# Will this change to a Trainium2 kernel pass its check?

The kernel runs 4 model parts in a row (aimv2, gmlpb, mamba370, rnnt) on the 8 cores of one Trainium2 chip. It is written with Tile and Bass and kept as a source tree under src/, which a build step joins into one file. The check builds it, runs it in the instruction-level simulator with the race detector on, and compares the outputs with a reference. The source before the change passes.

## The change

~~~diff
--- a/src/common/consts.py
+++ b/src/common/consts.py
@@ -9,6 +9,7 @@
     "row": (CONST + 1920, [1, 512], BF16),
     "eps": (CONST + 2944, [128, 1], F32),
     "fold": (CONST + 2976, [128, 128], F32),
+    "fold4": (CONST + 4672, [128, 128], F32),
 }
 def build(k):
     g = k.nc.gpsimd
@@ -19,10 +20,11 @@
         t = k[n][:]
         g.memset(t, 0.0)
         g.affine_select(out=t, in_=t, compare_op=ALU.not_equal, fill=1.0, base=0, pattern=[[-1, 128]], channel_multiplier=1)
-    t = k["fold"][:]
-    g.memset(t, 0.0)
-    for shift in (0, 64, -64):
-        g.affine_select(out=t, in_=t, compare_op=ALU.not_equal, fill=1.0, base=shift, pattern=[[-1, 128]], channel_multiplier=1)
+    for n, step, fill in (("fold", 64, 1.0), ("fold4", 32, 0.25)):
+        t = k[n][:]
+        g.memset(t, 0.0)
+        for shift in range(step - 128, 128, step):
+            g.affine_select(out=t, in_=t, compare_op=ALU.not_equal, fill=fill, base=shift, pattern=[[-1, 128]], channel_multiplier=1)
     t = k["causal"][:]
     g.memset(t, 1.0)
     g.affine_select(out=t, in_=t, compare_op=ALU.is_ge, fill=0.0, base=0, pattern=[[1, 128]], channel_multiplier=-1)
--- a/src/common/exchange.py
+++ b/src/common/exchange.py
@@ -2,8 +2,10 @@
     with k.tc.collective(replica_groups=[list(range(8))], shared_outs=[m[0] for m in moves], sems=len(moves)) as cc:
         counts = []
         for sem, (out, src, pattern) in zip(cc.sems, moves):
+            pattern, *sizes = pattern.split(";")
             how = "rearrange" if "S" in pattern.split("->")[0] else "repeat"
-            counts.append(cc.remote_dma_broadcast_einops(out, src, remote_sem=sem, **{how: pattern}))
+            sizes = {name: int(n) for name, n in (s.split("=") for s in sizes)}
+            counts.append(cc.remote_dma_broadcast_einops(out, src, remote_sem=sem, sizes=sizes or None, **{how: pattern}))
         for sem, count, (out, _, _) in zip(cc.sems, counts, moves):
             cc.wait_inc(sem, count, acquire=[out])
 
--- a/src/common/outputs.py
+++ b/src/common/outputs.py
@@ -11,6 +11,14 @@
         start(out=out[480:512, :].rearrange("(c r) f -> c r f", c=8), in_=g[:, A:AB, :])
     if rows >= ABC:
         start(out=out[512:768, :].rearrange("(c r) f -> c r f", c=8), in_=g[:, AB:ABC, :])
+def gather_halves(k, y3):
+    out = [k.nc.dram_tensor(f"y3_{h}", [CORES, 32, 512], BF16) for h in range(2)]
+    exchange.send(k, *[(g[:], y3[:, h, :], "R (j t) f -> S R t (j f);j=4") for h, g in enumerate(out)])
+    return out
+def store_halves(k, out, halves):
+    for h, g in enumerate(halves):
+        rows = out[240 * h:240 * h + 240, :].rearrange("(i c j) f -> c i (j f)", c=CORES, j=SEQ)
+        k.nc.sync.dma_start(out=rows, in_=g[:, 0:30, :].rearrange("c (i j) f -> c i (j f)", j=SEQ))
 def store_last(k, out, g):
     for n in range(2):
         k.nc.sync.dma_start(out=out[768:1280, 512 * n:512 * n + 512].rearrange("(c r) f -> c r f", c=8), in_=g[:, D * n:D * n + D, :])
--- a/src/mamba370/own.py
+++ b/src/mamba370/own.py
@@ -1,6 +1,7 @@
-from src.common.dims import AB, ALU
+from src.common.dims import AB, ACT, ALU
 from src.common.flips import flip, flip_out
 from src.common.norms import rstd
+from src.common.section import finished
 from src.common.vectors import column
 from src.mamba370.config import INNER
 def norm_in(k, ready, bank):
@@ -13,13 +14,12 @@
     view, c = flip(k, bank, k["hn"][:], AB, 4)
     return flip_out(k, k["send4"][:], view, c)
 def gains_out(k):
-    nc, dve = k.nc, k.dve
-    m = k["recv5"][:].rearrange("p c f l -> p (c f) l")
-    gained = dve(nc.vector.tensor_tensor(k["mg"][:], m, column(k, "mamba370_g_o", 16).unsqueeze(2).to_broadcast([128, 16, AB]), ALU.mult))
-    return gained, dve(nc.vector.tensor_tensor(k["sq"][:], m, m, ALU.mult))
+    nc, m, g = k.nc, k["recv5"][:].rearrange("p c f l -> p (c f) l"), column(k, "mamba370_g_o", 16)
+    gained = [k.dve(nc.vector.tensor_tensor(k["mg"][:, q:q + 8], m[:, q:q + 8], g[:, q:q + 8].unsqueeze(2).to_broadcast([128, 8, AB]), ALU.mult)) for q in (0, 8)]
+    return gained, k.act(nc.scalar.activation(k["sq"][:], m, ACT.Square))
 def sums(k, squared, bank):
     nc, pe, st = k.nc, k.pe, k["mstats"]
-    k.dve.hold(nc.tensor, squared)
+    k.act.hold(nc.tensor, squared)
     for q in range(16):
         last = nc.tensor.matmul(bank[0:AB, 0:1], k["sq"][:, q, :], k["ones"][:, 0:1], start=q == 0, stop=q == 15)
     c = pe(last)
@@ -28,14 +28,19 @@
     return rstd(k, st[0:AB, 5:6], st[0:AB, 4:5], [(k.dve, c)])
 def w_out(k, n, gained, scale, bank):
     nc, pe = k.nc, k.pe
-    k.dve.hold(nc.tensor, gained)
     for q in range(16):
-        k.stream.ready(nc.tensor, f"mwo{n}{q // 8}")
+        if q % 8 == 0:
+            k.dve.hold(nc.tensor, gained[q // 8])
+            k.stream.ready(nc.tensor, f"mwo{n}{q // 8}")
         last = nc.tensor.matmul(bank[0:AB, :], k["mg"][:, q, :], k[f"mwo{n}{q // 8}"][:, q % 8, :], start=q == 0, stop=q == 15)
-    c = pe(last)
-    for h in range(2):
-        k.stream.release(f"mwo{n}{h}", pe, c)
-    pe.hold(nc.vector, c)
-    k.act.hold(nc.vector, scale)
-    return k.dve(nc.vector.scalar_tensor_tensor(k["y2"][:, 512 * n:512 * n + 512], bank[0:AB, :], k["mstats"][0:AB, 5:6], k["y1"][0:AB, :], ALU.mult, ALU.add))
+        if q == 15:
+            c = pe(last)
+            for h in range(2):
+                k.stream.release(f"mwo{n}{h}", pe, c)
+            pe.hold(nc.vector, c)
+            scale()
+            c = k.dve(nc.vector.scalar_tensor_tensor(k["y2"][:, 512 * n:512 * n + 512], bank[0:AB, :], k["mstats"][0:AB, 5:6], k["y1"][0:AB, :], ALU.mult, ALU.add))
+            finished(k, "y2", (k.dve, c))
+        if q % 2:
+            yield
 
--- a/src/rnnt/drive.py
+++ b/src/rnnt/drive.py
@@ -11,7 +11,7 @@
         k.stream.ready(nc.tensor, "rin0", "rin1")
         for kt in range(4):
             nc.tensor.matmul(ps[0:A, :], xT[:, kt, :], k[f"rin{kt // 2}"][:, kt % 2, gate, :], start=kt == 0, stop=False)
-        c = pe(nc.tensor.matmul(ps[0:A, :], k["ones"][0:1, 0:A], k["rrow"][0:1, 512 * gate:512 * gate + 512], start=False, stop=True))
+        c = pe(nc.tensor.matmul(ps[0:A, :], k["ones"][0:1, 0:A], k["rrow"][:, 512 * gate:512 * gate + 512], start=False, stop=True))
         if i == 1:
             pe.hold(nc.vector, c)
             dve(nc.vector.tensor_copy(out[:, i, :], ps[0:A, :]))
--- a/src/rnnt/last.py
+++ b/src/rnnt/last.py
@@ -1,23 +1,32 @@
 from src.common.dims import SIGMOID, LN_EXP
+from src.common.feed import Feed
 from src.common.section import finished, section
 from src.mamba370 import own
 from src.rnnt.drive import drive
-from src.rnnt.loads import bias_rows
+from src.rnnt.loads import biases
 from src.rnnt.loop import loop
 from src.rnnt.mlp import mlp
 def last(k):
     nc = k.nc
     with section(k, "last"):
-        rows = bias_rows(k, k.io[2])
+        rows = biases(k, k.io[2])
+        padded = k.pool(nc.gpsimd.memset(k["trC"][:], 0.0))
         nc.scalar.preload_act_table_set(LN_EXP)
         gained, squared = own.gains_out(k)
+        first = Feed(own.w_out(k, 0, gained, lambda: k.act.hold(nc.vector, scale), k.bank[0]))
+        first.take(4)
         scale = own.sums(k, squared, k.bank[1])
         nc.scalar.preload_act_table_set(SIGMOID)
-        ready = own.w_out(k, 0, gained, scale, k.bank[0])
+        first.drain()
+        ready = k.dve.n
         k.io[2].hold(nc.tensor, rows)
         ready = drive(k, ready)
-        y2 = own.w_out(k, 1, gained, scale, k.bank[1])
-        finished(k, "y2", (k.dve, y2))
-        end = mlp(k, loop(k, ready))
+        k.io[2].hold(nc.vector, rows)
+        k.pool.hold(nc.vector, padded)
+        rest = Feed(own.w_out(k, 1, gained, lambda: None, k.bank[1]))
+        end = loop(k, ready, rest)
+        rest.drain()
+        nc.scalar.preload_act_table_set(LN_EXP)
+        end = mlp(k, end)
         finished(k, "y3", (k.dve, end))
 
--- a/src/rnnt/loads.py
+++ b/src/rnnt/loads.py
@@ -15,9 +15,11 @@
 DENSE = [("rwo", [128, 4, 512], _plain("rnnt_w_o", 0, 512, 0, 512))]
 DENSE += [(f"rup{h}", [128, 4, 1024], _plain("rnnt_w_mup", 1024 * h, 1024, 0, 512)) for h in range(2)]
 DENSE += [(f"rdn{h}", [128, 8, 512], _plain("rnnt_w_mdown", 0, 512, 1024 * h, 1024 * h + 1024)) for h in range(2)]
-def bias_rows(k, lane):
-    for i, n in enumerate(("b_in", "b_o", "b_mdown")):
-        b = k.ins[f"rnnt_{n}"].unsqueeze(0)
-        lane.dma(k.nc.sync.dma_start(out=k["rrow"][32 * i:32 * i + 1, 0:b.shape[1]], in_=b))
+def biases(k, lane):
+    start = k.nc.sync.dma_start
+    lane.dma(start(out=k["rrow"][:], in_=k.ins["rnnt_b_in"].unsqueeze(0)))
+    for t, name in (("bo", "rnnt_b_o"), ("bmd", "rnnt_b_mdown")):
+        for j in range(4):
+            lane.dma(start(out=k[t][32 * j:32 * j + 32, :], in_=k.ins[name][128 * j:128 * j + 128].partition_broadcast(32)))
     return lane.n
 
--- a/src/rnnt/loop.py
+++ b/src/rnnt/loop.py
@@ -13,12 +13,12 @@
 def drive_part(k, i):
     a, z = (k.bank[b] for b in BANKS[i % 2])
     for g in range(4):
-        nc_mm(k, a[32 * g:32 * g + 32, 128:384], k["sel"][0:A, i, :], k["drive"][:, 0:2, 128 * g:128 * g + 128], True)
+        mm(k, a[32 * g:32 * g + 32, 128:384], k["sel"][0:A, i, :], k["drive"][:, 0:2, 128 * g:128 * g + 128], True)
     for g in range(4):
-        nc_mm(k, z[32 * g:32 * g + 32, 0:128], k["sel"][0:A, i, :], k["drive"][:, 2, 128 * g:128 * g + 128], True)
-def nc_mm(k, out, lhsT, rhs, start, stop=False):
+        mm(k, z[32 * g:32 * g + 32, 0:128], k["sel"][0:A, i, :], k["drive"][:, 2, 128 * g:128 * g + 128], True)
+def mm(k, out, lhsT, rhs, start, stop=False):
     return k.nc.tensor.matmul(out, lhsT, rhs, start=start, stop=stop, skip_group_check=True)
-def loop(k, ready):
+def loop(k, ready, feed):
     nc, pe, act, dve = k.nc, k.pe, k.act, k.dve
     state = [k["state0"], k["state1"]]
     hb, rg, zg, ng, rn, rn2, zh, omz, nt = (k[n] for n in ("hb", "rg", "zg", "ng", "rn", "rn2", "zh", "omz", "nt"))
@@ -36,11 +36,12 @@
             for kt in range(4):
                 for g in range(4):
                     w = k[f"rback{kt // 2}"][:, kt % 2, gates, 128 * g:128 * g + 128]
-                    last = nc_mm(k, bank[32 * g:32 * g + 32, cols], k["trT"][:, i, 32 * kt:32 * kt + 32], w, False, kt == 3)
+                    last = mm(k, bank[32 * g:32 * g + 32, cols], k["trT"][:, i, 32 * kt:32 * kt + 32], w, False, kt == 3)
             pe.hold(nc.scalar, pe(last))
             act(nc.scalar.activation((rg if bank is a else zg)[:], bank[:, 128:256] if bank is a else bank[:, 0:128], ACT.Sigmoid))
         if i + 1 < STEPS:
             drive_part(k, i + 1)
+        feed.take()
         act.hold(nc.vector, act.n - 1)
         dve(nc.vector.tensor_tensor(rn[:], rg[:], a[:, 0:128], ALU.mult))
         dve.hold(nc.vector)
--- a/src/rnnt/mlp.py
+++ b/src/rnnt/mlp.py
@@ -1,37 +1,98 @@
-from src.common.dims import A, ACT, ALU
-from src.common.flips import flip, flip_out
-from src.common.norms import row_stats
+from src.common.dims import ACT, ALU, BF16
+from src.common.norms import rstd
 from src.common.vectors import column
+from src.rnnt.loop import mm
+HALF = 30
+def residual(k, h, ready):
+    k.dve.hold(k.nc.tensor, ready)
+    k.stream.ready(k.nc.tensor, "rwo")
+    for kt in range(-1, 4):
+        for j in range(4):
+            out, cols = k.bank[2 * h][32 * j:32 * j + 32, 0:128], slice(128 * j, 128 * j + 128)
+            if kt < 0:
+                last = mm(k, out, k["ident"][0:64, HALF * h:HALF * h + 32], k["y2"][:, cols], True)
+            else:
+                last = mm(k, out, k["trC"][:, kt, HALF * h:HALF * h + 32], k["rwo"][:, kt, cols], False, kt == 3)
+    return k.pe(last)
+def statistics(k, h, count):
+    nc, dve, x3, st = k.nc, k.dve, k["x3"], k["rstats"]
+    k.pe.hold(nc.vector, count)
+    dve(nc.vector.tensor_tensor(x3[:, h, :], k.bank[2 * h][:, 0:128], k["bo"][:], ALU.add))
+    dve.hold(nc.vector)
+    dve(nc.vector.bn_stats(st[:, 8 + 6 * h:14 + 6 * h], x3[:, h, :]))
+    dve.hold(nc.vector)
+    return dve(nc.vector.bn_aggr(st[:, 2 * h:2 * h + 2], st[:, 8 + 6 * h:14 + 6 * h]))
+def norm(k):
+    nc, pe, act, dve, st = k.nc, k.pe, k.act, k.dve, k["rstats"]
+    rows = st[:, 0:4].rearrange("p (h s) -> p s h", s=2)
+    mean, spread = st[:, 4:6], st[:, 6:8]
+    dve.hold(nc.tensor)
+    c = pe(nc.tensor.matmul(k.bank[1][:, 0:2], k["fold4"][:], rows[:, 0], start=True, stop=True))
+    pe.hold(nc.vector, c)
+    dve(nc.vector.tensor_copy(mean, k.bank[1][:, 0:2]))
+    dve.hold(nc.vector)
+    dve(nc.vector.tensor_tensor(spread, rows[:, 0], mean, ALU.subtract))
+    dve.hold(nc.vector)
+    dve(nc.vector.tensor_tensor(spread, spread, spread, ALU.mult))
+    dve.hold(nc.vector)
+    dve.hold(nc.tensor, dve(nc.vector.tensor_tensor(spread, spread, rows[:, 1], ALU.add)))
+    c = pe(nc.tensor.matmul(k.bank[1][:, 0:2], k["fold4"][:], spread, start=True, stop=True))
+    act.hold(nc.vector, rstd(k, st[:, 20:22], k.bank[1][:, 0:2], [(pe, c)]))
+    for h in range(2):
+        last = nc.vector.tensor_scalar(k["rhn"][:, h, :], k["x3"][:, h, :], st[:, 4 + h:5 + h], st[:, 20 + h:21 + h], ALU.subtract, ALU.mult)
+    dve.hold(nc.tensor, dve(last))
+    ps = k.bank[7][:].bitcast(BF16)
+    for h in range(2):
+        last = nc.tensor.transpose(ps[:, 128 * h:128 * h + 128], k["rhn"][:, h, :], k["ident"][:])
+    pe.hold(nc.vector, pe(last))
+    g, b = column(k, "rnnt_g_m", 4), column(k, "rnnt_b_m", 4)
+    view = ps[:, 0:256].rearrange("p (h j t) -> p j h t", h=2, j=4)
+    for j in range(4):
+        last = nc.vector.tensor_scalar(k["rhT"][:, j], view[:, j], g[:, j:j + 1], b[:, j:j + 1], ALU.mult, ALU.add)
+    return dve(last)
+def up(k, ready):
+    nc, pe, act, dve, bias = k.nc, k.pe, k.act, k.dve, column(k, "rnnt_b_mup", 16)
+    dve.hold(nc.tensor, ready)
+    k.stream.ready(nc.tensor, "rup0", "rup1", "rdn0", "rdn1")
+    done = []
+    for g in range(4):
+        bank = k.bank[2 + g]
+        for i in range(4):
+            f = 4 * g + i
+            for kt in range(4):
+                last = nc.tensor.matmul(bank[:, 64 * i:64 * i + 64], k[f"rup{f // 8}"][:, kt, 128 * (f % 8):128 * (f % 8) + 128], k["rhT"][:, kt], start=kt == 0, stop=kt == 3)
+        c = pe(last)
+        out = k["rhid"][:, 4 * g:4 * g + 4, :]
+        if g % 2:
+            pe.hold(nc.vector, c)
+            dve.hold(nc.vector)
+            dve(nc.vector.tensor_tensor(k["rtmp"][:], bank[:, 0:256].rearrange("p (i t) -> p i t", i=4), bias[:, 4 * g:4 * g + 4].unsqueeze(2).to_broadcast([128, 4, 64]), ALU.add))
+            dve.hold(nc.vector)
+            done.append((dve, dve(nc.vector.tensor_scalar(out, k["rtmp"][:], 0.0, None, ALU.max))))
+        else:
+            pe.hold(nc.scalar, c)
+            for i in range(4):
+                last = nc.scalar.activation(out[:, i], bank[:, 64 * i:64 * i + 64], ACT.Relu, bias=bias[:, 4 * g + i:4 * g + i + 1])
+            done.append((act, act(last)))
+    return done
+def down(k, done):
+    nc, pe, dve, bank = k.nc, k.pe, k.dve, k.bank[6]
+    dve(nc.vector.tensor_tensor(k["x3"][:], k["x3"][:], k["bmd"][:].unsqueeze(1).to_broadcast([128, 2, 128]), ALU.add))
+    for f in range(16):
+        lane, c = done[f // 4]
+        lane.hold(nc.tensor, c)
+        for h in range(2):
+            for j in range(4):
+                last = mm(k, bank[32 * j:32 * j + 32, 128 * h:128 * h + 128], k["rhid"][:, f, 32 * h:32 * h + 32], k[f"rdn{f // 8}"][:, f % 8, 128 * j:128 * j + 128],
+                          f == 0 and h == 0, f == 15 and h == 1)
+    c = pe(last)
+    for name in ("rwo", "rup0", "rup1", "rdn0", "rdn1"):
+        k.stream.release(name, pe, c)
+    pe.hold(nc.vector, c)
+    dve.hold(nc.vector)
+    return dve(nc.vector.tensor_tensor(k["y3"][:], bank[:, 0:256].rearrange("p (h f) -> p h f", h=2), k["x3"][:], ALU.add))
 def mlp(k, ready):
-    nc, pe, act, dve, one, row = k.nc, k.pe, k.act, k.dve, k["ones"], k["rrow"]
-    x3, hn, hT, hid, y3, st = (k[n] for n in ("x3", "rhn", "rhT", "rhid", "y3", "rstats"))
-    up = column(k, "rnnt_b_mup", 16)
-    dve.hold(nc.tensor, ready)
-    ps = k.bank[0]
-    k.stream.ready(nc.tensor, "rwo", "rup0", "rup1", "rdn0", "rdn1")
-    for kt in range(4):
-        nc.tensor.matmul(ps[0:A, :], k["trC"][:, kt, :], k["rwo"][:, kt, :], start=kt == 0, stop=False)
-    pe.hold(nc.vector, pe(nc.tensor.matmul(ps[0:A, :], one[32:33, 0:A], row[32:33, 0:512], start=False, stop=True)))
-    c = dve(nc.vector.tensor_tensor(x3[:], ps[0:A, :], k["y2"][0:A, 0:512], ALU.add))
-    act.hold(nc.vector, row_stats(k, st, x3, A, 1, [(dve, c)]))
-    c = dve(nc.vector.tensor_scalar(hn[:], x3[:], st[:, 0:1], st[:, 2:3], ALU.subtract, ALU.mult))
-    dve.hold(nc.tensor, c)
-    view, c = flip(k, k.bank[7], hn[:], A, 4)
-    dve.hold(nc.tensor, flip_out(k, hT[:], view, c, column(k, "rnnt_g_m", 8)))
-    free = {}
-    for f in range(16):
-        ps = k.bank[1 + f % 2]
-        act.hold(nc.tensor, free.get(f % 2, 0))
-        for kt in range(4):
-            last = nc.tensor.matmul(ps[:, 0:A], k[f"rup{f // 8}"][:, kt, 128 * (f % 8):128 * (f % 8) + 128], hT[:, kt, :], start=kt == 0, stop=kt == 3)
-        pe.hold(nc.scalar, pe(last))
-        free[f % 2] = act(nc.scalar.activation(hid[:, f, :], ps[:, 0:A], ACT.Relu, bias=up[:, f:f + 1]))
-    ps = k.bank[3]
-    for f in range(16):
-        act.hold(nc.tensor, act.n - 15 + f)
-        nc.tensor.matmul(ps[0:A, :], hid[:, f, :], k[f"rdn{f // 8}"][:, f % 8, :], start=f == 0, stop=False)
-    pe.hold(nc.vector, pe(nc.tensor.matmul(ps[0:A, :], one[64:65, 0:A], row[64:65, 0:512], start=False, stop=True)))
-    for name in ("rwo", "rup0", "rup1", "rdn0", "rdn1"):
-        k.stream.release(name, pe, pe.n)
-    return dve(nc.vector.tensor_tensor(y3[:], ps[0:A, :], x3[:], ALU.add))
+    for h in range(2):
+        statistics(k, h, residual(k, h, ready))
+    return down(k, up(k, norm(k)))
 
--- a/src/rnnt/plan.py
+++ b/src/rnnt/plan.py
@@ -2,7 +2,7 @@
 from src.common.dims import A, BF16, F32, STEPS
 from src.rnnt.config import DIM, GATES
 PLAN = {
-    "rrow": (W + 16896, [128, GATES], BF16),
+    "rrow": (W + 16896, [1, GATES], BF16),
     "rxT": (W, [128, 4, A], BF16),
     "drive": (W + 512, [A, 3, DIM], BF16),
     "trT": (W + 3584, [128, STEPS + 1, 128], BF16),
@@ -10,12 +10,15 @@
     "state1": (W + 29184, [128, 128], F32),
     "hb": (W + 29696, [128, 128], BF16),
     **{n: (W + 29952 + 512 * i, [128, 128], F32) for i, n in enumerate(("rg", "zg", "ng", "rn", "rn2", "zh", "omz", "nt"))},
-    "trC": (W + 34048, [128, 4, A], BF16),
-    "x3": (W + 34560, [A, DIM], F32),
-    "rhn": (W + 36608, [A, DIM], BF16),
-    "rhT": (W + 37632, [128, 4, A], BF16),
-    "rhid": (W + 38144, [128, 16, A], BF16),
-    "y3": (W + 42000 // 32 * 32, [A, DIM], BF16),
-    "rstats": (W + 40064, [A, 32], F32),
+    "trC": (W + 34048, [128, 4, 64], BF16),
+    "bo": (W + 19968, [128, 128], BF16),
+    "bmd": (W + 20224, [128, 128], BF16),
+    "x3": (W + 34560, [128, 2, 128], F32),
+    "rhn": (W + 35584, [128, 2, 128], BF16),
+    "rhT": (W + 36096, [128, 4, 64], BF16),
+    "rtmp": (W + 36608, [128, 4, 64], F32),
+    "rhid": (W + 37632, [128, 16, 64], BF16),
+    "y3": (W + 39680, [128, 2, 128], BF16),
+    "rstats": (W + 40192, [128, 24], F32),
 }
 
--- a/src/schedule.py
+++ b/src/schedule.py
@@ -2,7 +2,7 @@
 from src.aimv2.attention import attention
 from src.aimv2.dense import dense
 from src.common import consts, exchange, outputs, vectors
-from src.common.dims import A, AB, ABC
+from src.common.dims import AB, ABC
 from src.common.section import section
 from src.gmlpb import loads as gmlpb_loads
 from src.gmlpb.dense_out import dense_out
@@ -36,6 +36,5 @@
     outputs.store(k, outs[1], y1, ABC)
     y2, = outputs.gather(k, ("y2_all", k["y2"][:]))
     outputs.store(k, outs[2], y2, AB)
-    y3, = outputs.gather(k, ("y3_all", k["y3"][:]))
-    outputs.store(k, outs[3], y3, A)
+    outputs.store_halves(k, outs[3], outputs.gather_halves(k, k["y3"]))
 
~~~

## Review

The change moves the rnnt tail to a 128-partition layout and adds the constant fold4 at CONST + 4672. Which files of src hold the memory map and the feed?

~~~text
$ wc -l src/*
    1 src/NAME
   67 src/aimv2/attend.py
   77 src/aimv2/attention.py
   12 src/aimv2/config.py
   55 src/aimv2/dense.py
   26 src/aimv2/down.py
   42 src/aimv2/gate_up.py
   31 src/aimv2/loads.py
   62 src/aimv2/norm.py
   46 src/aimv2/plan.py
   54 src/aimv2/project.py
   39 src/aimv2/qkv.py
   37 src/aimv2/scores.py
  206 src/build.py
   19 src/common/arena.py
   31 src/common/consts.py
   10 src/common/dims.py
    8 src/common/exchange.py
   23 src/common/feed.py
   15 src/common/flips.py
   34 src/common/kit.py
   31 src/common/lanes.py
   17 src/common/norms.py
   16 src/common/outputs.py
   20 src/common/section.py
   40 src/common/stream.py
   45 src/common/vectors.py
    2 src/gmlpb/config.py
   76 src/gmlpb/dense_in.py
   26 src/gmlpb/dense_out.py
   34 src/gmlpb/loads.py
   23 src/gmlpb/plan.py
   30 src/gmlpb/position.py
   27 src/gmlpb/spatial.py
   26 src/main.py
    3 src/mamba370/config.py
   39 src/mamba370/link.py
   13 src/mamba370/loads.py
   55 src/mamba370/mix.py
   40 src/mamba370/own.py
   39 src/mamba370/plan.py
   66 src/mamba370/project.py
   46 src/mamba370/sequence.py
   23 src/mamba370/weights.py
    2 src/rnnt/config.py
   23 src/rnnt/drive.py
   22 src/rnnt/last.py
   22 src/rnnt/loads.py
   61 src/rnnt/loop.py
   36 src/rnnt/mlp.py
   20 src/rnnt/plan.py
   40 src/schedule.py
 1858 total
~~~

The listing shows src/common/arena.py, src/common/feed.py and a plan.py in each of the four parts. The constants end with fold at CONST + 2976, 512 bytes per partition, so up to CONST + 3488; fold4 would begin at CONST + 4672. Where do CONST, WORK and the next region begin in src/common/arena.py?

~~~text
$ cat -n src/common/arena.py | sed -n '1,19p'
1	from concourse import mybir
2	from src.common.dims import BF16, F32
3	KB = 1024
4	TOTAL = 206 * KB
5	CONST = 0
6	RECV = 6 * KB
7	WORK = 22 * KB
8	RING = 86 * KB
9	SLOT = 8 * KB
10	SLOTS = 14
11	EXTRA = RING + SLOT * SLOTS
12	class Arena:
13	    def __init__(self, nc):
14	        self.nc = nc
15	        self.slab = nc.alloc_sbuf_tensor("arena", [128, TOTAL], mybir.dt.uint8)
16	        self.base = 16512
17	        self.bank = [nc.alloc_psum_tensor(f"bank{b}", [128, 512], F32) for b in range(8)]
18	    def place(self, name, offset, shape, dtype=BF16):
19	        return self.nc.alloc_sbuf_tensor_at(name, list(shape), dtype, offset=self.base + offset)
~~~

RECV begins at 6144. At which offsets do the vectors of src/common/vectors.py lie, and does fold4 at CONST + 4672 share bytes with one of them?

~~~text
$ cat -n src/common/vectors.py | sed -n '1,45p'
1	import concourse.bass as bass
2	from src.common.arena import CONST
3	from src.common.dims import BF16, F32
4	from src.common.flips import flip, flip_out
5	FIRST = {"gmlpb_g_a0": 0, "gmlpb_b_a0": 4, "mamba370_g_a": 8, "mamba370_g_o": 16, "taps": 32, "rnnt_g_m": 48, "rnnt_b_m": 52, "rnnt_b_mup": 56}
6	ROWS = 72
7	PLAN = {
8	    "rows": (CONST + 3488, [ROWS, 128], BF16),
9	    "cols": (CONST + 3744, [128, ROWS], F32),
10	    "urows": (CONST + 4032, [16, 96], BF16),
11	    "ucols": (CONST + 4224, [96, 16], F32),
12	    "skip": (CONST + 4288, [128, 2], BF16),
13	    "hdt": (CONST + 4320, [4, 8], BF16),
14	    "hf": (CONST + 4352, [4, 8], F32),
15	    "h0": (CONST + 4384, [128, 128], BF16),
16	    "ghalf": (CONST + 4640, [128, 4], F32),
17	}
18	def column(k, name, n):
19	    return k["cols"][:, FIRST[name]:FIRST[name] + n]
20	def load(k, lane):
21	    nc, ins, rows = k.nc, k.ins, k["rows"]
22	    start, pid = nc.gpsimd.dma_start, nc.gpsimd.partition_id()
23	    for name, lo in FIRST.items():
24	        if name != "taps":
25	            src = ins[name].rearrange("(k p) -> k p", p=128)
26	            lane.dma(start(out=rows[lo:lo + src.shape[0], :], in_=src))
27	    taps, lo = ins["mamba370_taps"], FIRST["taps"]
28	    for f in range(2):
29	        lane.dma(start(out=rows[lo + 4 * f:lo + 4 * f + 4, :], in_=taps[:, bass.ds(pid * 256 + 128 * f, 128)]))
30	        lane.dma(start(out=rows[lo + 8 + 4 * f:lo + 12 + 4 * f, :], in_=taps[:, 2048 + 128 * f:2176 + 128 * f]))
31	    lane.dma(start(out=k["urows"][:], in_=ins["gmlpb_b_in0"][0:1536].rearrange("(u p) -> u p", p=96)))
32	    for h in range(4):
33	        out = k["skip"][64 * (h % 2):64 * (h % 2) + 64, h // 2:h // 2 + 1]
34	        lane.dma(start(out=out, in_=ins["mamba370_skip"][h:h + 1].partition_broadcast(64), allow_slow_non_contiguous=True))
35	    for i, n in enumerate(("dt_bias", "a_log")):
36	        lane.dma(start(out=k["hdt"][:, i:i + 1], in_=ins[f"mamba370_{n}"].unsqueeze(1), allow_slow_non_contiguous=True))
37	    for g in range(4):
38	        lane.dma(start(out=k["h0"][32 * g:32 * g + 6, :], in_=ins["rnnt_h0"][:, 128 * g:128 * g + 128]))
39	    return lane.n
40	def turn(k, banks):
41	    view, c = flip(k, banks[0], k["rows"], ROWS, 1)
42	    flip_out(k, k["cols"][:].unsqueeze(1), view, c)
43	    view, c = flip(k, banks[1], k["urows"], 16, 1, 96)
44	    flip_out(k, k["ucols"][:].unsqueeze(1), view, c)
45	    k.dve(k.nc.vector.tensor_copy(k["hf"][:, 0:1], k["hdt"][:, 0:1]))
~~~

fold4 is clear: ghalf ends at CONST + 4656, RECV begins at 6144. At which offsets in src/rnnt/plan.py do the tiles of the recurrent part lie before the change?

~~~text
$ cat -n src/rnnt/plan.py | sed -n '1,20p'
1	from src.common.arena import WORK as W
2	from src.common.dims import A, BF16, F32, STEPS
3	from src.rnnt.config import DIM, GATES
4	PLAN = {
5	    "rrow": (W + 16896, [128, GATES], BF16),
6	    "rxT": (W, [128, 4, A], BF16),
7	    "drive": (W + 512, [A, 3, DIM], BF16),
8	    "trT": (W + 3584, [128, STEPS + 1, 128], BF16),
9	    "state0": (W + 28672, [128, 128], F32),
10	    "state1": (W + 29184, [128, 128], F32),
11	    "hb": (W + 29696, [128, 128], BF16),
12	    **{n: (W + 29952 + 512 * i, [128, 128], F32) for i, n in enumerate(("rg", "zg", "ng", "rn", "rn2", "zh", "omz", "nt"))},
13	    "trC": (W + 34048, [128, 4, A], BF16),
14	    "x3": (W + 34560, [A, DIM], F32),
15	    "rhn": (W + 36608, [A, DIM], BF16),
16	    "rhT": (W + 37632, [128, 4, A], BF16),
17	    "rhid": (W + 38144, [128, 16, A], BF16),
18	    "y3": (W + 42000 // 32 * 32, [A, DIM], BF16),
19	    "rstats": (W + 40064, [A, 32], F32),
20	}
~~~

Where do y2, mg, sq, recv5 and mstats lie in src/mamba370/plan.py, and do they share bytes with the rnnt tiles that the change moves?

~~~text
$ cat -n src/mamba370/plan.py | sed -n '1,39p'
1	from src.common.arena import RECV
2	from src.common.arena import WORK as W
3	from src.common.dims import AB, BF16, CORES, F32
4	from src.mamba370.config import DIM, T
5	PLAN = {
6	    "wf": (W + 6144, [128, 4, 772], BF16),
7	    "dtap": (W + 41728, [128, 16, 128], BF16),
8	    "hn": (W + 16896, [AB, 512], BF16),
9	    "mjunk": (W + 17920, [AB, 512], BF16),
10	    "send4": (W + 18944, [128, 4, AB], BF16),
11	    "mstats": (W + 64896, [128, 8], F32),
12	    "recv4": (RECV + 8704, [128, CORES, 4, AB], BF16),
13	    "mhT": (W + 20480, [128, 4, T], BF16),
14	    "pre": (W + 24576, [128, 4, 516], BF16),
15	    "u": (W + 28704, [128, 4, T], BF16),
16	    "zs": (W + 32800, [128, 2, T], BF16),
17	    "xb": (W + 34848, [4, T], F32),
18	    "ab": (W + 36896, [4, T], F32),
19	    "dt": (W + 38944, [4, T], F32),
20	    "run": (W + 47872, [4, T], F32),
21	    "th0": (W + 49920, [128, T], BF16),
22	    "th1": (W + 50944, [128, T], BF16),
23	    "runc": (W + 51968, [128, 4, 4], F32),
24	    "dtc": (W + 52032, [128, 4, 4], F32),
25	    "vd": (W + 52096, [128, 4, 4, 64], BF16),
26	    "gtd": (W + 54144, [128, 4, 128], BF16),
27	    "gto": (W + 55168, [128, 768], BF16),
28	    "fdd": (W + 56704, [128, 4, 128], BF16),
29	    "fdo": (W + 57728, [128, 768], BF16),
30	    "dg": (W + 59264, [128, 4, 128], F32),
31	    **{f"ltd{i}": (W + 61312 + 1024 * i, [128, 4, 128], BF16) for i in range(2)},
32	    **{f"lto{i}": (W + (63360 if i == 0 else 4096), [128, 768], BF16) for i in range(2)},
33	    "mix": (W, [128, T], F32),
34	    "send5": (W + 2048, [128, CORES, 2, AB], BF16),
35	    "recv5": (RECV + 12800, [128, CORES, 2, AB], BF16),
36	    "mg": (W + 24576, [128, 16, AB], BF16),
37	    "sq": (W + 26624, [128, 16, AB], BF16),
38	    "y2": (W + 22528, [AB, DIM], BF16),
39	}
~~~

bo and bmd fill W + 19968 to 20480; y2 starts at 22528; mg ends at 26624, below state0 at 28672. The change now sends pieces of w_out through Feed and takes those of the second w_out inside the loop. In src/common/feed.py, how many steps does take make by default, and what do take and drain do when the generator has ended?

~~~text
$ cat -n src/common/feed.py | sed -n '1,23p'
1	class Feed:
2	    def __init__(self, *pieces):
3	        self.queue = list(pieces)
4	    def add(self, *pieces):
5	        self.queue += pieces
6	    def take(self, n=1):
7	        for i in range(n):
8	            while self.queue:
9	                try:
10	                    next(self.queue[0])
11	                    break
12	                except StopIteration:
13	                    self.queue.pop(0)
14	            else:
15	                return i
16	        return n
17	    def drain(self):
18	        while self.take():
19	            pass
20	def warm(k, bank, n, columns=512):
21	    for _ in range(n):
22	        last = k.nc.tensor.matmul(bank[:, 0:columns], k["ones"][:], k["ones"][:, 0:1].to_broadcast([128, columns]), start=True, stop=True)
23	    return k.pe(last)
~~~

The change alters src/rnnt/loop.py by feed.take after drive_part, while act.n - 1 and dve.hold follow. Which banks and lanes does the loop use, and which counts could the work of the feed shift?

~~~text
$ cat -n src/rnnt/loop.py | sed -n '1,61p'
1	from src.common.dims import A, ACT, ALU, BF16, SEQ, STEPS
2	BANKS = ((4, 5), (2, 3))
3	def turn(k, slot, src, ready):
4	    nc, pe, dve = k.nc, k.pe, k.dve
5	    dve.hold(nc.tensor, ready)
6	    pt = k.bank[6][:].bitcast(BF16)
7	    pe.hold(nc.vector, pe(nc.tensor.transpose(pt[:, 0:128], src, k["ident"][:])))
8	    c = dve(nc.vector.tensor_copy(k["trT"][:, slot, :], pt[:, 0:128]))
9	    if slot:
10	        view = pt[:, 0:128].rearrange("p (g b) -> p g b", g=4)[:, :, 0:SEQ]
11	        dve(nc.vector.tensor_copy(k["trC"][:, :, SEQ * (slot - 1):SEQ * slot], view))
12	    return c
13	def drive_part(k, i):
14	    a, z = (k.bank[b] for b in BANKS[i % 2])
15	    for g in range(4):
16	        nc_mm(k, a[32 * g:32 * g + 32, 128:384], k["sel"][0:A, i, :], k["drive"][:, 0:2, 128 * g:128 * g + 128], True)
17	    for g in range(4):
18	        nc_mm(k, z[32 * g:32 * g + 32, 0:128], k["sel"][0:A, i, :], k["drive"][:, 2, 128 * g:128 * g + 128], True)
19	def nc_mm(k, out, lhsT, rhs, start, stop=False):
20	    return k.nc.tensor.matmul(out, lhsT, rhs, start=start, stop=stop, skip_group_check=True)
21	def loop(k, ready):
22	    nc, pe, act, dve = k.nc, k.pe, k.act, k.dve
23	    state = [k["state0"], k["state1"]]
24	    hb, rg, zg, ng, rn, rn2, zh, omz, nt = (k[n] for n in ("hb", "rg", "zg", "ng", "rn", "rn2", "zh", "omz", "nt"))
25	    first = dve(nc.vector.tensor_copy(state[0][:], k["h0"][:]))
26	    flipped = turn(k, 0, k["h0"][:], first)
27	    for lane, c in ready:
28	        lane.hold(nc.tensor, c)
29	    k.stream.ready(nc.tensor, "rback0", "rback1")
30	    drive_part(k, 0)
31	    for i in range(STEPS):
32	        a, z = (k.bank[b] for b in BANKS[i % 2])
33	        old, new = state[i % 2], state[1 - i % 2]
34	        dve.hold(nc.tensor, flipped)
35	        for bank, cols, gates in ((a, slice(0, 256), slice(0, 2)), (z, slice(0, 128), 2)):
36	            for kt in range(4):
37	                for g in range(4):
38	                    w = k[f"rback{kt // 2}"][:, kt % 2, gates, 128 * g:128 * g + 128]
39	                    last = nc_mm(k, bank[32 * g:32 * g + 32, cols], k["trT"][:, i, 32 * kt:32 * kt + 32], w, False, kt == 3)
40	            pe.hold(nc.scalar, pe(last))
41	            act(nc.scalar.activation((rg if bank is a else zg)[:], bank[:, 128:256] if bank is a else bank[:, 0:128], ACT.Sigmoid))
42	        if i + 1 < STEPS:
43	            drive_part(k, i + 1)
44	        act.hold(nc.vector, act.n - 1)
45	        dve(nc.vector.tensor_tensor(rn[:], rg[:], a[:, 0:128], ALU.mult))
46	        dve.hold(nc.vector)
47	        dve.hold(nc.scalar, dve(nc.vector.tensor_tensor(rn2[:], rn[:], a[:, 256:384], ALU.add)))
48	        act.hold(nc.vector, act.n)
49	        act(nc.scalar.activation(ng[:], rn2[:], ACT.Tanh))
50	        dve(nc.vector.tensor_tensor(zh[:], zg[:], old[:], ALU.mult))
51	        dve(nc.vector.tensor_scalar(omz[:], zg[:], -1.0, 1.0, ALU.mult, ALU.add))
52	        act.hold(nc.vector)
53	        dve.hold(nc.vector)
54	        dve(nc.vector.tensor_tensor(nt[:], ng[:], omz[:], ALU.mult))
55	        dve.hold(nc.vector)
56	        c = dve(nc.vector.tensor_tensor(hb[:], nt[:], zh[:], ALU.add))
57	        dve(nc.vector.tensor_tensor(new[:], nt[:], zh[:], ALU.add))
58	        flipped = turn(k, i + 1, hb[:], c)
59	    for h in range(2):
60	        k.stream.release(f"rback{h}", pe, pe.n)
61	    return dve.n
~~~

Hazards: bank 1 reuse by the late w_out, y1 overwritten while still read, pool entering the section, start flags in bank 6, the exchange pattern. Which banks and waits does drive use in src/rnnt/drive.py?

~~~text
$ cat -n src/rnnt/drive.py | sed -n '1,23p'
1	from src.common.dims import A
2	from src.common.flips import flip, flip_out
3	def drive(k, ready):
4	    nc, pe, act, dve = k.nc, k.pe, k.act, k.dve
5	    xT, out = k["rxT"], k["drive"]
6	    dve.hold(nc.tensor, ready)
7	    view, c = flip(k, k.bank[7], k["y2"][0:A, 0:512], A, 4)
8	    dve.hold(nc.tensor, flip_out(k, xT[:], view, c))
9	    for i, gate in enumerate((0, 2, 1)):
10	        ps = k.bank[2 + i]
11	        k.stream.ready(nc.tensor, "rin0", "rin1")
12	        for kt in range(4):
13	            nc.tensor.matmul(ps[0:A, :], xT[:, kt, :], k[f"rin{kt // 2}"][:, kt % 2, gate, :], start=kt == 0, stop=False)
14	        c = pe(nc.tensor.matmul(ps[0:A, :], k["ones"][0:1, 0:A], k["rrow"][0:1, 512 * gate:512 * gate + 512], start=False, stop=True))
15	        if i == 1:
16	            pe.hold(nc.vector, c)
17	            dve(nc.vector.tensor_copy(out[:, i, :], ps[0:A, :]))
18	        else:
19	            pe.hold(nc.scalar, c)
20	            act(nc.scalar.copy(out[:, i, :], ps[0:A, :]))
21	    for h in range(2):
22	        k.stream.release(f"rin{h}", pe, c)
23	    return [(dve, dve.n), (act, act.n)]
~~~

drive holds the count ready on the tensor engine, uses banks 7 and 2 to 4, and copies the middle one on vector. In src/mamba370/own.py, which engine reads bank 1 in sums, and what orders it before w_out writes bank 1 again?

~~~text
$ cat -n src/mamba370/own.py | sed -n '1,40p'
1	from src.common.dims import AB, ALU
2	from src.common.flips import flip, flip_out
3	from src.common.norms import rstd
4	from src.common.vectors import column
5	from src.mamba370.config import INNER
6	def norm_in(k, ready, bank):
7	    nc, dve, act, y, st = k.nc, k.dve, k.act, k["y1"], k["mstats"]
8	    dve.hold(nc.vector, ready)
9	    c = dve(nc.vector.scalar_tensor_tensor(k["mjunk"][:], y[0:AB, :], 1 / 512, y[0:AB, :], ALU.mult, ALU.mult, accum_out=st[0:AB, 0:1]))
10	    act.hold(nc.vector, rstd(k, st[0:AB, 1:2], st[0:AB, 0:1], [(dve, c)]))
11	    c = dve(nc.vector.tensor_scalar(k["hn"][:], y[0:AB, :], st[0:AB, 1:2], None, ALU.mult))
12	    dve.hold(nc.tensor, c)
13	    view, c = flip(k, bank, k["hn"][:], AB, 4)
14	    return flip_out(k, k["send4"][:], view, c)
15	def gains_out(k):
16	    nc, dve = k.nc, k.dve
17	    m = k["recv5"][:].rearrange("p c f l -> p (c f) l")
18	    gained = dve(nc.vector.tensor_tensor(k["mg"][:], m, column(k, "mamba370_g_o", 16).unsqueeze(2).to_broadcast([128, 16, AB]), ALU.mult))
19	    return gained, dve(nc.vector.tensor_tensor(k["sq"][:], m, m, ALU.mult))
20	def sums(k, squared, bank):
21	    nc, pe, st = k.nc, k.pe, k["mstats"]
22	    k.dve.hold(nc.tensor, squared)
23	    for q in range(16):
24	        last = nc.tensor.matmul(bank[0:AB, 0:1], k["sq"][:, q, :], k["ones"][:, 0:1], start=q == 0, stop=q == 15)
25	    c = pe(last)
26	    pe.hold(nc.vector, c)
27	    c = k.dve(nc.vector.tensor_scalar(st[0:AB, 4:5], bank[0:AB, 0:1], 1 / INNER, None, ALU.mult))
28	    return rstd(k, st[0:AB, 5:6], st[0:AB, 4:5], [(k.dve, c)])
29	def w_out(k, n, gained, scale, bank):
30	    nc, pe = k.nc, k.pe
31	    k.dve.hold(nc.tensor, gained)
32	    for q in range(16):
33	        k.stream.ready(nc.tensor, f"mwo{n}{q // 8}")
34	        last = nc.tensor.matmul(bank[0:AB, :], k["mg"][:, q, :], k[f"mwo{n}{q // 8}"][:, q % 8, :], start=q == 0, stop=q == 15)
35	    c = pe(last)
36	    for h in range(2):
37	        k.stream.release(f"mwo{n}{h}", pe, c)
38	    pe.hold(nc.vector, c)
39	    k.act.hold(nc.vector, scale)
40	    return k.dve(nc.vector.scalar_tensor_tensor(k["y2"][:, 512 * n:512 * n + 512], bank[0:AB, :], k["mstats"][0:AB, 5:6], k["y1"][0:AB, :], ALU.mult, ALU.add))
~~~

Bank 1 is read by vector in sums, the first w_out's vector step comes later on vector, and drive holds that count on the tensor engine, so bank 1 is ordered before rest. The mamba370 plan did not place y1, which w_out reads. Where does y1 lie in src/gmlpb/plan.py, and does it share bytes with rnnt tiles?

~~~text
$ cat -n src/gmlpb/plan.py | sed -n '1,23p'
1	from src.common.arena import EXTRA, RECV
2	from src.common.arena import WORK as W
3	from src.common.dims import ABC, BF16, CORES, F32
4	from src.gmlpb.config import DIM, HALF, T
5	WPP = [W + 12352, W + 13888, W + 16640, W + 18176, *(EXTRA + 1536 * i for i in range(4))]
6	PLAN = {
7	    **{f"wpp{i}": (WPP[i], [ABC, CORES, ABC], BF16) for i in range(8)},
8	    "y1": (W + 15552, [ABC, DIM], BF16),
9	    "wposT": (W + 20480, [ABC, CORES, T], BF16),
10	    "gs": (W + 41728, [ABC, HALF], BF16),
11	    "bs": (W + 44800, [ABC, HALF], BF16),
12	    "brow": (W + 47872, [128, HALF], BF16),
13	    "gxn": (W + 50976, [ABC, DIM], BF16),
14	    "ghT": (W + 52000, [128, 4, ABC], BF16),
15	    "gstats": (W + 52768, [ABC, 32], F32),
16	    "gv": (W + 52896, [ABC, HALF], F32),
17	    "send3": (W + 52896, [ABC, CORES, 2, ABC], BF16),
18	    "prod": (W + 55968, [ABC, 16, ABC], BF16),
19	    "gvn": (W + 59040, [ABC, HALF], BF16),
20	    "uT": (W + 62112, [ABC, 16, ABC], BF16),
21	    "recv2": (RECV + 2560, [ABC, CORES, 192], BF16),
22	    "recv3": (RECV + 5632, [ABC, CORES, 2, ABC], BF16),
23	}
~~~

y1 runs from W + 15552 for 1024 bytes to W + 16576, below rrow at W + 16896 and above trT, which starts at W + 3584; the final size of trT needs STEPS. Does any y0 tile share bytes with bo, bmd or the moved rnnt tiles?

~~~text
$ grep -rnE '"y0_|y0_\{|"x1_|^(A|AB|ABC|D|SEQ|STEPS|CORES)\b|A, AB|io\[2\]|issue\(|W \+ (19|20|22|3[4-9]|40)[0-9]{3}|W \+ \(' src
src/aimv2/down.py:14:    return dve(nc.vector.tensor_tensor(k["y0_0"][:, cols], bank[0:ABC, :], k["x1_0"][:, cols], ALU.add))
src/aimv2/down.py:26:    return dve(nc.vector.tensor_tensor(k["y0_1"][:], bank[:], k["x1_1"][:], ALU.add))
src/aimv2/config.py:1:from src.common.dims import A, AB, ABC, B, C, D
src/aimv2/project.py:6:    x0, x1 = k["x1_0"], k["x1_1"]
src/aimv2/project.py:24:    x0, x1, h0, h1 = k["x1_0"], k["x1_1"], k["h2_0"], k["h2_1"]
src/aimv2/plan.py:8:    "wqkv": (W + 20480, [128, 8, 3, 128], BF16),
src/aimv2/plan.py:12:    "garows": (W + 34400, [8, 128], BF16),
src/aimv2/plan.py:13:    "ga": (W + 34400 + 256, [128, 8], F32),
src/aimv2/plan.py:14:    "stats1": (W + 34688, [128, 2, 16], F32),
src/aimv2/plan.py:15:    "junk0": (W + 34816, [128, DIM], BF16),
src/aimv2/plan.py:16:    "junk1": (W + 36864, [128, DIM], BF16),
src/aimv2/plan.py:17:    **{f"xn{i}": (W + 38912 + 2048 * i, [128, DIM], BF16) for i in range(XN)},
src/aimv2/plan.py:19:    **{f"pT{i}": (W + 38912 + 1024 * i, [128, 512], BF16) for i in range(PT)},
src/aimv2/plan.py:31:    "x1_0": (W, [ABC, DIM], F32),
src/aimv2/plan.py:32:    "x1_1": (W + 4096, [128, 512], F32),
src/aimv2/plan.py:36:    "y0_0": (W + 12352, [ABC, DIM], BF16),
src/aimv2/plan.py:37:    "y0_1": (W + 14400, [128, 512], BF16),
src/aimv2/plan.py:40:    "sg0": (W + 39808, [128, 3, OWN], BF16),
src/aimv2/plan.py:41:    "sg1": (W + 40768, [128, 3, OWN], BF16),
src/aimv2/dense.py:18:        k.stream.issue("down02")
src/aimv2/dense.py:25:        ready = gate_up(k, ready, lambda g: k.stream.issue(ISSUE[g]) if g in ISSUE else None)
src/aimv2/attention.py:47:        k.stream.issue("up4")
src/aimv2/attention.py:61:        k.stream.issue("down00")
src/aimv2/loads.py:3:from src.common.dims import A, AB, ABC, B, C, D
src/aimv2/gate_up.py:41:        issue(g)
src/schedule.py:5:from src.common.dims import A, AB, ABC
src/schedule.py:33:    first, rest, y1 = outputs.gather(k, ("y0_first", k["y0_0"][:]), ("y0_rest", k["y0_1"][:]), ("y1_all", k["y1"][:]))
src/common/outputs.py:2:from src.common.dims import A, AB, ABC, BF16, CORES, D, SEQ
src/common/dims.py:4:CORES = 8
src/common/dims.py:6:STEPS, SEQ = 10, 6
src/common/dims.py:7:A, B, C, D = 60, 4, 32, 64
src/common/dims.py:8:AB, ABC, OWN = A + B, A + B + C, A + B + C + D
src/common/stream.py:14:    def issue(self, upto):
src/gmlpb/dense_in.py:15:    x, st, xn = k["y0_0"], k["gstats"], k["gxn"]
src/gmlpb/plan.py:9:    "wposT": (W + 20480, [ABC, CORES, T], BF16),
src/gmlpb/dense_out.py:22:        c = dve(nc.vector.tensor_tensor(y[:], k.bank[5][0:ABC, :], k["y0_0"][:, 0:512], ALU.add))
src/gmlpb/loads.py:1:from src.common.dims import A, AB, ABC, CORES, rows_a
src/gmlpb/position.py:1:from src.common.dims import A, AB, ABC, BF16
src/mamba370/mix.py:1:from src.common.dims import A, AB, ACT, ALU, CORES, STEPS
src/mamba370/project.py:1:from src.common.dims import A, AB, ACT, ALU, CORES, STEPS
(55 lines in all)
~~~

y0_0 covers W + 12352 to 14400 and y0_1 W + 14400 to 15424, untouched by rrow, bo, bmd or tiles above W + 28672; STEPS is 10. What do the docs say of start in a PSUM bank?

~~~text
$ grep -rnE 'strict_dest|einops.*(element|descriptor|contiguous|group)|pending.zero|zero region|start=True|race detector.*(same engine|in order|order)|same engine.*(order|race|wait)|tile_critical.*(wait|entry|engine)|Square' docs
(library or docs, not printed)
~~~

The docs page 02-psum.md says that a matmul with start set clears the has_written bits, not the data, of the bank in those 32-partition quadrants that it writes, so bank 6 in down and the four pieces in up keep their values. The 128 by 64 output against 128 by 2 by 32 input in norm stays open, as do the grouped send pattern and the section entry. Bank 1 and the offsets of fold4, y1, y2, bo and bmd are closed by the lines shown. Does the changed kernel pass?

## Verdict

1. The change spreads the rnnt tail over 128 partitions in two halves, runs the second w_out inside the loop, squares on the scalar engine and sends y3 in halves.
2. Memory: ghalf ends at CONST + 4640 + 16 = 4656, below fold4 at 4672, which ends at 5184, below RECV at 6144. bo and bmd fill W + 19968 to 20480; y2 starts at 22528. y1, read late, ends at 16576, below rrow at 16896; mg ends at 26624, below state0 at 28672.
3. Bank 1: vector reads sums before the first w_out's step; drive holds that count on the tensor engine, so the second w_out follows. Its eight yields end within ten loop steps.
4. Counts: w_out adds no scalar increment, so act.n - 1 in the loop keeps its meaning.
5. Padding: vector holds the pool count before writing trC; the tensor engine holds vector later.
6. PSUM: start clears bits, not data, per bank and quadrant (02-psum.md), so bank 6 halves accumulate and the pieces in up survive.
7. Statistics: fold4 averages four equal pieces, then variance plus squared mean offset. Row order: five steps of 48 rows per half, 240.
8. Open: unequal axes in the rhT tensor_scalar, the grouped send pattern, four scalar activations with one signal, and the pool's section entry. The axes weigh most; all are likely accepted.

Forecast: passes.

## The check

~~~text
tile_stack_aimv2_gmlpb_mamba370_rnnt.py: 50 modules, 1795 lines
Relative error of output 0 in the simulator: 3.386e-03
Relative error of output 1 in the simulator: 5.303e-03
Relative error of output 2 in the simulator: 7.127e-03
Relative error of output 3 in the simulator: 8.397e-03
1 passed
~~~

## What the pass rests on

The changed kernel passed, with relative error 8.397e-03 on output 3, which leaves the reason to be tested. The memset of trC on gpsimd is new, and vector writes the same tile in the loop. Among the uses of the pool lane in src, does any other hold order vector or the tensor engine behind that memset?

~~~text
$ grep -rnE '\bpool\b|trC' src
src/aimv2/attention.py:36:                scaled[2] = (k.pool, scale_weight(k, 2, w[2], nc.gpsimd, k.pool))
src/aimv2/attention.py:45:        k.pool.hold(nc.gpsimd, k.pool(nc.gpsimd.memset(k["h0"][:], 0.0)))
src/aimv2/qkv.py:5:    k.pool(k.nc.gpsimd.memset(k["v"][:, :, 128:129], 1.0))
src/common/kit.py:21:        self.pe, self.act, self.dve, self.pool = self.engine_lanes = [Lane(tc, n) for n in ("pe", "act", "dve", "pool")]
src/gmlpb/position.py:10:        c = k.pool(g.tensor_copy(out[:, :, AB:ABC], src[:, 512:768].rearrange("p (c r) -> p c r", c=8)))
src/gmlpb/position.py:12:            k.stream.release(name, k.pool, c)
src/mamba370/project.py:6:    k.pool(nc.gpsimd.memset(k["pre"][:, :, 0:4], 0.0))
src/mamba370/project.py:8:    for t, (engine, lane) in enumerate(((nc.vector, k.dve), (nc.scalar, k.act), (nc.vector, k.dve), (nc.gpsimd, k.pool))):
src/rnnt/last.py:13:        padded = k.pool(nc.gpsimd.memset(k["trC"][:], 0.0))
src/rnnt/last.py:25:        k.pool.hold(nc.vector, padded)
src/rnnt/loop.py:11:        dve(nc.vector.tensor_copy(k["trC"][:, :, SEQ * (slot - 1):SEQ * slot], view))
src/rnnt/mlp.py:15:                last = mm(k, out, k["trC"][:, kt, HALF * h:HALF * h + 32], k["rwo"][:, kt, cols], False, kt == 3)
src/rnnt/plan.py:13:    "trC": (W + 34048, [128, 4, 64], BF16),
~~~

The pool lane in src/rnnt appears in last.py alone, at line 13 for the memset of trC and line 25 for the hold on vector; loop.py line 11 writes trC on vector and mlp.py line 15 reads it. With line 25 taken away, does the race detector report the memset against the copy in the loop?

last.py line 25 makes vector wait for the gpsimd memset of trC before loop.py line 11 copies each step's columns into the same tile on vector. Through that wait the tensor engine's reads at mlp.py line 15 also come after the memset, with its zero columns 60 to 63. The grep of src found no other hold on the pool lane in src/rnnt. Without it the memset and the copies are unordered writes to the same bytes, so the race detector should stop the run.

~~~diff
--- a/src/rnnt/last.py
+++ b/src/rnnt/last.py
@@ -22,7 +22,6 @@
         k.io[2].hold(nc.tensor, rows)
         ready = drive(k, ready)
         k.io[2].hold(nc.vector, rows)
-        k.pool.hold(nc.vector, padded)
         rest = Feed(own.w_out(k, 1, gained, lambda: None, k.bank[1]))
         end = loop(k, ready, rest)
         rest.drain()
~~~

A data race: the run likely raises RaceCondition between the gpsimd memset of trC at last.py line 13 and the vector tensor_copy of loop.py line 11, before any output is compared.

~~~text
tile_stack_aimv2_gmlpb_mamba370_rnnt.py: 50 modules, 1794 lines
E   concourse.bass_interp.WorkerRaceCondition: Worker process crashed during simulation: 1 (exit code 1), 2 (exit code 1), 3 (exit code 1), 4 (exit code 1), 5 (exit code 1), 6 (exit code 1), 7 (exit code 1), 8 (exit code 1)
E   Worker 1 raised bass_rust.RaceCondition: Single-core race (core 0)
E   WRITE(timed_kernel/trC_2659) without proper synchronization with prior op WRITE(timed_kernel/trC_2659) which is Pool instruction #96, but this WRITE is only synchronized with Pool instructions through #95.
E   Prior Instruction I-2660 :  PL Memset out=[dt.bfloat16@timed_kernel/trC_2659_set:[[256, 128], [1, 256]]] mode=Const constant=0  update:S[pool]++1 layer=timed_kernel
E   Current Instruction I-2838 : DVE TensorCopy out=[dt.bfloat16@timed_kernel/trC_2659_set:[[256, 128], [64, 4], [1, 6]]] in=[dt.bfloat16@bank6_set:[[1024, 128], [32, 4], [1, 6]]]  update:S[dve]++1 layer=timed_kernel
E   Prior WRITE AP: PhysicalAccessPattern(ap=[[256, 128], [1, 256]], offset=0, dtype=dt.bfloat16, dynamic_ap_info=None, memref='timed_kernel/trC_2659', memsetref='timed_kernel/trC_2659_set', shape_register=None, bass_ap=None)
E   Current WRITE AP: PhysicalAccessPattern(ap=[[256, 128], [64, 4], [1, 6]], offset=0, dtype=dt.bfloat16, dynamic_ap_info=None, memref='timed_kernel/trC_2659', memsetref='timed_kernel/trC_2659_set', shape_register=None, bass_ap=None)
E   Shadow view of prior WRITE:1908
E   Shadow view of current WRITE:2053
E   Prior Instruction Traceback:
E     File "test_sim_stack_aimv2_gmlpb_mamba370_rnnt.py", line 1161, in test_tile_stack_aimv2_gmlpb_mamba370_rnnt
E       _rtest()
E     File "test_sim_stack_aimv2_gmlpb_mamba370_rnnt.py", line 867, in test_tile_stack_aimv2_gmlpb_mamba370_rnnt
E       _ret = tile_stack_aimv2_gmlpb_mamba370_rnnt_kernel(tc, ins, outs)
E     File "src/main.py:26, in tile_stack_aimv2_gmlpb_mamba370_rnnt_kernel
E       schedule__run(k)
E     File "src/schedule.py:32, in schedule__run
E       rnnt_last__last(k)
E     File "src/rnnt/last.py:13, in rnnt_last__last
E       padded = k.pool(nc.gpsimd.memset(k["trC"][:], 0.0))
E   Current Instruction Traceback:
E     File "test_sim_stack_aimv2_gmlpb_mamba370_rnnt.py", line 1161, in test_tile_stack_aimv2_gmlpb_mamba370_rnnt
E       _rtest()
E     File "test_sim_stack_aimv2_gmlpb_mamba370_rnnt.py", line 867, in test_tile_stack_aimv2_gmlpb_mamba370_rnnt
E       _ret = tile_stack_aimv2_gmlpb_mamba370_rnnt_kernel(tc, ins, outs)
E     File "src/main.py:26, in tile_stack_aimv2_gmlpb_mamba370_rnnt_kernel
E       schedule__run(k)
E     File "src/schedule.py:32, in schedule__run
E       rnnt_last__last(k)
E     File "src/rnnt/last.py:26, in rnnt_last__last
E       end = rnnt_loop__loop(k, ready, rest)
E     File "src/rnnt/loop.py:59, in rnnt_loop__loop
E       flipped = rnnt_loop__turn(k, i + 1, hb[:], c)
E     File "src/rnnt/loop.py:11, in rnnt_loop__turn
E       dve(nc.vector.tensor_copy(k["trC"][:, :, common_dims__SEQ * (slot - 1):common_dims__SEQ * slot], view))
E   caused by RuntimeError: in instruction I-2838: OpDebugInfo(OpDebugInfoData { op_name: None, tensorizer_id: None, filename: Some("tile_stack_aimv2_gmlpb_mamba370_rnnt.py"), lineno: Some(1497), bass_funcname: Some("rnnt_loop__turn"), kernel_name: Some("test_tile_stack_aimv2_gmlpb_mamba370_rnnt:timed_kernel"), 
E   (The other workers' errors are in this exception's `raised`, and on stderr.)
1 failed
~~~

## Why

In src/rnnt/last.py the changed kernel clears trC with a gpsimd memset at line 13 that increments the pool semaphore, and line 25 holds vector on that count before the loop copies columns into trC at src/rnnt/loop.py line 11. The changed kernel passed; with line 25 removed, the race detector raised RaceCondition between the memset, Pool instruction #96, and the vector TensorCopy, which was synchronized with Pool instructions only through #95. No run isolates the other parts of the change, such as the new tile offsets, the reuse of bank 1, the start flags in bank 6 or the grouped send of y3. The source before the change, with no gpsimd memset of trC, passes; with that memset, the version with the pool wait before the copies passed and the one without it failed.

Read before the verdict: src/common/arena.py:1-19, src/common/vectors.py:1-45, src/rnnt/plan.py:1-20, src/mamba370/plan.py:1-39, src/common/feed.py:1-23, src/rnnt/loop.py:1-61, src/rnnt/drive.py:1-23, src/mamba370/own.py:1-40, src/gmlpb/plan.py:1-23.
